# Will this change to a Trainium2 kernel pass its check?

The kernel runs 3 model parts in a row (loftr, citri, dsdec) on the 8 cores of one Trainium2 chip. It is written with Tile and Bass and kept as a source tree under src/, which a build step joins into one file. The check builds it, runs it in the instruction-level simulator with the race detector on, and compares the outputs with a reference. The source before the change passes.

## The change

~~~diff
--- a/src/common/arena.py
+++ b/src/common/arena.py
@@ -14,7 +14,7 @@
     ("ident", [128, 128], BF), ("ones5", [128, 128], BF), ("ones10", [128, 128], BF), ("ones11", [128, 128], BF),
     ("e0", [128, 182], BF), ("edge", [128, 4], F32), ("eps", [128, 2], F32), ("brow", [128, 4, 512], BF),
     ("vr1", [8, 128], BF), ("vr1b", [20, 128], BF), ("vc1", [128, 28], F32), ("vr2", [88, 128], BF), ("vr2b", [57, 128], BF), ("vc2", [128, 145], F32),
-    ("vr3", [32, 128], BF), ("vc3", [128, 32], F32), ("turn", [64, 64], BF), ("gc", [6, 512], BF), ("cs", [64, 2], F32), ("csb", [64, 2], BF),
+    ("vr3", [32, 128], BF), ("vc3", [128, 32], F32), ("turn", [64, 64], BF), ("dbgt", [2, 72], BF), ("gc", [6, 512], BF), ("cs", [64, 2], F32), ("csb", [64, 2], BF),
 ]
 ACT1 = [
     ("x", [128, 2, 512], BF), ("xh", [128, 2, 512], BF), ("st1", [128, 2, 6], F32), ("mv1", [128, 2, 2], F32), ("rs1", [128, 2], F32),
--- a/src/common/exchange.py
+++ b/src/common/exchange.py
@@ -65,4 +65,18 @@
     order = mybir.DependencyInfo(mybir.DependencyClass.Sync, mybir.DependencyReason.DATA)
     k.tc.add_manual_dep(store.ins, send.ins.name, order, reason="behind the send")
     k.tc.no_sync_barrier()
+def debug(k, dbg, loc):
+    pool = k.nc.gpsimd
+    for arm in pool.switch_core_id(n=CHIP_ARMS):
+        rank = arm.logical % 8
+        if rank:
+            pool.remote_sem_update(remote_sem=dbg[rank], local_sem=loc, **target(arm, 0))
+            pool.wait_ge(loc, engines(arm))
+            for j in range(1, 8):
+                pool.nop().then_inc(dbg[j], engines(BY_CORE[j]))
+def debug_wait(k, dbg, engine, e):
+    for j in range(1, 8):
+        engine.wait_ge(dbg[j], engines(BY_CORE[j]))
+        c = 4 * j + 32 * e
+        engine.dma_start(out=k.a.dbgt[:, c:c + 4], in_=k.a.dbgt[:, 64:68]).then_inc(k.small[4], 16)
 
--- a/src/schedule.py
+++ b/src/schedule.py
@@ -15,7 +15,7 @@
     return k.tc.tile_critical(name=f"section{i}", done=done)
 def first(k):
     with section(k, 0, "01234567", "ident ones5 ones10 ones11 e0 eps edge x vr1 vr1b brow vc1 xh st1 mv1 rs1 hT neg ek kk vv qT sn sd wk wv wq wo "
-                 "vr2 vr2b vc2 gl vr3 gc csb", (0, 4, k.a.ssend[:])):
+                 "vr2 vr2b vc2 gl vr3 gc csb dbgt", (0, 4, k.a.ssend[:])):
         load.start(k)
         n = consts.fixed(k, START)
         k.nc.tensor.wait_ge(k.dve, 1)
@@ -35,13 +35,20 @@
         n = consts.means(k, n)
         n = state.blank(k, n)
         consts.warm(k, 3, 24)
+        k.nc.vector.memset(k.a.dbgt[:], 0.0).then_inc(k.dve, 1)
+        n = n._replace(dve=n.dve + 1)
+        k.dbg = [[k.tc.alloc_semaphore(f"dbg{e}_{j}", fresh=True) for j in range(8)] for e in range(2)]
+        k.loc = [k.tc.alloc_semaphore(f"dloc{e}") for e in range(2)]
+        k.nc.gpsimd.wait_ge(k.mark[0], 4)
+        exchange.debug(k, k.dbg[0], k.loc[0])
         close(k, n, k.fin[0])
     return n
 def second(k, n):
     a = k.a
     with section(k, 1, "01234567", "ident e0 ones5 ones10 eps edge sall sn sd qT neg mixT x brow wo x1b mu1 c1 c1q rs2 h2 gb1 vc1 vc2 diag wmup hid1 wmdown wup "
-                 "wdown wsq wex y0c y0o vr3 vc3 csb cs turn ub mu2 c2 c2q rs3 gb2 hid2 wq3 wkv wuk lat0 lat1 lat2 lat3 lat4 lat5 rot qs qpad latz PT",
+                 "wdown wsq wex y0c y0o vr3 vc3 csb cs turn ub mu2 c2 c2q rs3 gb2 hid2 wq3 wkv wuk lat0 lat1 lat2 lat3 lat4 lat5 rot qs qpad latz PT dbgt",
                  (11, 1, a.h3[:])):
+        exchange.debug_wait(k, k.dbg[0], k.nc.sync, 0)
         stream.behind(k, 1)
         n = load3.columns(k, n)
         n = mlp.bias(k, n)
@@ -79,9 +86,12 @@
         close(k, n, k.fin[7])
     k.tc.no_sync_barrier()
     ffn.parts(k, n)
-    with section(k, 8, "01234567", "ident ones5 y0o vc2 hid2 precv wdown yT ysum ysb wsq wuk wukT lat0 lat1 lat2 latT", (1, 3, a.e2s[:])):
+    with section(k, 8, "01234567", "ident ones5 y0o vc2 hid2 precv wdown yT ysum ysb wsq wuk wukT lat0 lat1 lat2 latT dbgt", (1, 3, a.e2s[:])):
         n = ffn.down(k, n)
         n = gate.squeeze(k, n, k.mark[1])
+        k.nc.gpsimd.wait_ge(k.mark[1], 3)
+        exchange.debug(k, k.dbg[1], k.loc[1])
+        exchange.debug_wait(k, k.dbg[1], k.nc.sync, 1)
         n = cache.keys(k, n)
         n = cache.latents(k, n, 0, ((3, 5, 7), (4, 6, 1)), ((k.act, n.act), (k.dve, n.dve)))
         consts.warm(k, 0, 20)
@@ -176,6 +186,7 @@
     with section(k, 6, "014", "hidall wdown3 fall fs xn y2T y2r ident"):
         n = d = ffn3.down(k, n)
         final.send(k, d)
+        k.nc.gpsimd.wait_ge(k.small[4], 240)
         k.nc.gpsimd.wait_ge(k.sent[3], 48)
         n = final.total(k, n)
         close(k, n, k.fin[6])
~~~

## Review

The diff adds fourteen DMA increments of 16 to k.small[4] in debug_wait and one wait for 240 in section 6. From that name: which lines of src/ name k.small, or set, increment, wait on or clear it?

~~~text
$ grep -rnE 'small\b' src
src/citri/load.py:9:    consts.rows(k.nc.sync, k.small[1], k.a.vr2, [k.ins["citri_taps0"]])
src/citri/load.py:10:    consts.rows(k.nc.sync, k.small[2], k.a.vr2b, [k.ins["citri_" + v] for v in ("g_a0", "b_a0", "b_up0", "b_down0", "b_sq0", "b_ex0", "ls0")])
src/citri/load.py:12:    k.nc.tensor.wait_ge(k.small[1], 16)
src/citri/load.py:16:    k.nc.tensor.wait_ge(k.small[2], 112)
src/schedule.py:119:        n = latent.run(k, n, k.small[10])
src/schedule.py:134:        n = attend.context(k, n, k.small[10])
src/common/consts.py:32:    engine.dma_start(out=k.a.edge[:], in_=masks[bass.ds(pid, 1), :, :].rearrange("o p f -> (o p) f")).then_inc(k.small[4], 16)
src/common/kernel.py:14:        self.small = [tc.alloc_semaphore(f"small{i}") for i in range(13)]
src/loftr/norm.py:7:    nc.vector.wait_ge(k.small[5 + t], (16, 48)[t])
src/loftr/norm.py:38:    nc.tensor.wait_ge(k.small[0], 32)
src/loftr/query.py:8:    nc.tensor.wait_ge(k.small[7], 96)
src/loftr/kv.py:7:    for i, (w, sem, bank) in enumerate(((a.wk, k.small[8], KEYS[t]), (a.wv, k.small[9], VALUES[t]))):
src/loftr/kv.py:18:    k.nc.vector.wait_ge(k.small[4], 16)
src/loftr/kv.py:34:    nc.scalar.wait_ge(k.small[4], 16)
src/loftr/load.py:15:        sp.dma_start(out=a.x[first:first + n, tile, :], in_=x[bass.ds(at, n), :]).then_inc(k.small[5 + tile], 16)
src/loftr/load.py:16:    sp.nop().then_inc(k.small[11], 1)
src/loftr/load.py:18:    consts.rows(act, k.small[0], a.vr1, [ins["loftr_g_a"], ins["loftr_b_a"]])
src/loftr/load.py:20:    for i, (sem, w, b) in enumerate(((k.small[8], "w_k", "b_k"), (k.small[9], "w_v", "b_v"))):
src/loftr/load.py:21:        act.wait_ge(k.small[11], i)
src/loftr/load.py:27:    bias(sp, k.small[7], 2, "b_q")
src/loftr/load.py:28:    bias(sp, k.small[7], 3, "b_o")
src/loftr/load.py:29:    consts.rows(sp, k.small[7], a.vr1b, [ins["loftr_" + v] for v in ("g_m", "b_m", "b_mup", "b_mdown")])
src/loftr/load.py:30:    sp.wait_ge(k.small[9], 32)
src/loftr/load.py:35:    k.nc.tensor.wait_ge(k.small[7], 96)
src/dsdec/query.py:37:    nc.tensor.wait_ge(k.small[12], 16)
src/dsdec/load.py:6:    consts.rows(sp, k.small[3], a.vr3, [ins["dsdec_g_a"], ins["dsdec_g_m"]])
src/dsdec/load.py:7:    sp.dma_start(out=a.gc[:], in_=ins["dsdec_g_c"].rearrange("(o c) -> o c", o=1).broadcast_to([6, 512])).then_inc(k.small[3], 16)
src/dsdec/load.py:10:            sp.dma_start(out=a.csb[32 * h:32 * h + 32, i:i + 1], in_=ins[name].rearrange("o c -> c o")).then_inc(k.small[3], 16)
src/dsdec/load.py:12:    k.nc.tensor.wait_ge(k.small[3], 112)
src/dsdec/load.py:20:    nc.vector.wait_ge(k.small[3], 112)
src/dsdec/load.py:48:    k.nc.scalar.dma_start(out=k.a.wkv[:], in_=k.ins["dsdec_w_kv"].rearrange("(b p) c -> p b c", p=128)).then_inc(k.small[12], 16)
~~~

The grep showed one other increment of small[4], 16 at consts.py:32, which with fourteen times 16 from the diff makes 240, and waits for 16 at kv.py:18 and 34. Those waits might be met by debug copies. From the exchange hunk: what do target, engines, BY_CORE and the existing sends in exchange.py do, and which semaphores do they move?

~~~text
$ cat -n src/common/exchange.py | sed -n '1,70p'
1	from concourse import mybir
2	from concourse.libnrt import ArmIdentity
3	from concourse.replica_groups import get_dma_mask_from_physical
4	CHIP_ARMS = 128
5	EVERY = [list(range(8))]
6	def broadcast(tc, *moves):
7	    with tc.collective(replica_groups=EVERY, shared_outs=[dst for dst, _, _ in moves], sems=len(moves)) as cc:
8	        incs = [cc.remote_dma_broadcast_einops(dst, src, remote_sem=recv, **pattern) for (dst, src, pattern), recv in zip(moves, cc.sems)]
9	        for (dst, _, _), recv, inc in zip(moves, cc.sems, incs):
10	            cc.wait_inc(recv, inc, acquire=[dst])
11	        return cc.last_trigger
12	GATHER = dict(repeat="R p f -> S p R f")
13	ARMS = 128
14	EVERY = [list(range(8))]
15	def broadcast(tc, *moves):
16	    with tc.collective(replica_groups=EVERY, shared_outs=[dst for dst, _, _ in moves], sems=len(moves)) as cc:
17	        incs = [cc.remote_dma_broadcast_einops(dst, src, remote_sem=recv, **pattern) for (dst, src, pattern), recv in zip(moves, cc.sems)]
18	        for (dst, _, _), recv, inc in zip(moves, cc.sems, incs):
19	            cc.wait_inc(recv, inc, acquire=[dst])
20	        return cc.last_trigger
21	GATHER = dict(repeat="R p f -> S p R f")
22	def target(arm, rank, arms):
23	    pa = arms[arm.logical - arm.logical % 8 + rank]
24	    return dict(pid=pa.pnc, routing_id=pa.rid, dma_engine_mask=get_dma_mask_from_physical(arm.pa.phys, pa.phys))
25	ARMS = [ArmIdentity(k, n=CHIP_ARMS) for k in range(CHIP_ARMS)]
26	BY_CORE = {arm.logical: arm for arm in ARMS}
27	def target(arm, rank):
28	    pa = BY_CORE[arm.logical - arm.logical % 8 + rank].pa
29	    return dict(pid=pa.pnc, routing_id=pa.rid, dma_engine_mask=get_dma_mask_from_physical(arm.pa.phys, pa.phys))
30	def engines(arm, rank=0):
31	    return bin(target(arm, rank)["dma_engine_mask"]).count("1")
32	def arrivals(count):
33	    (total,) = {sum(engines(BY_CORE[c + r]) for r in range(1, 8)) for c in range(0, CHIP_ARMS, 8)}
34	    return total * count
35	def to_rank0(k, places, ready, far, sent, ends=()):
36	    pool = k.nc.gpsimd
37	    for arm in pool.switch_core_id(n=CHIP_ARMS):
38	        rank = arm.logical % 8
39	        if rank:
40	            for sem, value in ready:
41	                pool.wait_ge(sem, value)
42	            for dst, src in places[rank]:
43	                pool.remote_dma(dst, src, remote_sem=far, local_sem=sent, **target(arm, 0))
44	            pool.nop().then_inc(far, arrivals(len(places[rank])))
45	            for sem, count in ends:
46	                pool.wait_ge(sem, engines(arm) * count)
47	def to_partner(k, credit, ready, count, dst, src, there):
48	    pool = k.nc.gpsimd
49	    for arm in pool.switch_core_id(n=CHIP_ARMS):
50	        other = target(arm, arm.logical % 8 ^ 1)
51	        assert engines(arm, arm.logical % 8 ^ 1) == 16
52	        if credit:
53	            pool.remote_sem_update(remote_sem=credit, local_sem=k.sent[3], **other)
54	            pool.wait_ge(credit, 16)
55	        pool.wait_ge(ready, count)
56	        pool.remote_dma(dst, src, remote_sem=there, local_sem=k.sent[3], **other)
57	def landed(k, every, far, count, own, mark):
58	    sp = k.nc.sync
59	    sp.clobber_nop([sp.lower_ap(every[:, :])])
60	    for sem, value in ((far, arrivals(count)), own):
61	        sp.wait_ge(sem, value)
62	    sp.nop().then_inc(mark, 1)
63	def store(k, every, out, send):
64	    store = k.nc.sync.dma_start(out=out[:, :], in_=every[:, :], cond=k.nc.sync.partition_id() == 0, max_dma_last_dim=512)
65	    order = mybir.DependencyInfo(mybir.DependencyClass.Sync, mybir.DependencyReason.DATA)
66	    k.tc.add_manual_dep(store.ins, send.ins.name, order, reason="behind the send")
67	    k.tc.no_sync_barrier()
~~~

The grep showed both consumers of the first small[4] increment in kv.py, at 18 and 34. From those lines: which engines wait there, what stands before and after, and which mark or dve count is raised behind the waits?

~~~text
$ cat -n src/loftr/kv.py | sed -n '1,60p'
1	from src.common.ops import AF, OP
2	from src.loftr.config import TILES
3	KEYS, VALUES = (2, 3), (6, 7)
4	def project(k, n, t, h):
5	    nc, a = k.nc, k.a
6	    first, m = TILES[t]
7	    for i, (w, sem, bank) in enumerate(((a.wk, k.small[8], KEYS[t]), (a.wv, k.small[9], VALUES[t]))):
8	        out = a.f32(bank)[:m, :]
9	        nc.tensor.wait_ge(sem, 32)
10	        nc.tensor.matmul(out, a.e0[:, 0:m], a.brow[:, i, :], start=True, stop=False)
11	        for b in range(4):
12	            if i == 0:
13	                nc.tensor.wait_ge(*((k.act, h.act - (3, 1)[t] + b) if b < 2 else (k.dve, h.dve - (3, 1)[t] + b - 2)))
14	            ins = nc.tensor.matmul(out, a.hT[:, b, first:first + m], w[:, b, :], start=False, stop=b == 3)
15	        ins.then_inc(k.pe, 1)
16	    return n._replace(pe=n.pe + 2)
17	def counts(k, n):
18	    k.nc.vector.wait_ge(k.small[4], 16)
19	    for t, (first, m) in enumerate(TILES):
20	        k.nc.vector.tensor_copy(k.a.vv[:m, t, :, 64:65], k.a.edge[:m, t:t + 1].unsqueeze(1).broadcast_to([m, 4, 1])).then_inc(k.dve, 1)
21	    return n._replace(dve=n.dve + 2)
22	def activate(k, n, t, pe):
23	    nc, a = k.nc, k.a
24	    first, m = TILES[t]
25	    p = a.f32(KEYS[t])[:m, :]
26	    nc.vector.wait_ge(k.pe, pe - 1)
27	    nc.vector.tensor_scalar(a.neg[:m, t, :], p, 0.0, None, OP.min).then_inc(k.dve, 1)
28	    nc.scalar.wait_ge(k.dve, n.dve + 1)
29	    nc.scalar.activation(out=a.ek[:m, t, :], in_=a.neg[:m, t, :], func=AF.Exp).then_inc(k.act, 1)
30	    nc.vector.wait_ge(k.act, n.act + 1)
31	    nc.vector.scalar_tensor_tensor(a.kk[:m, t, :], p, 0.0, a.ek[:m, t, :], OP.max, OP.add).then_inc(k.dve, 1)
32	    v = a.f32(VALUES[t])[:m, :].rearrange("p (g c) -> p g c", g=4)
33	    mask = a.edge[:m, t:t + 1]
34	    nc.scalar.wait_ge(k.small[4], 16)
35	    nc.scalar.wait_ge(k.pe, pe)
36	    nc.scalar.activation(out=a.vv[:m, t, :, 0:64], in_=v[:, :, 0:64], func=AF.Copy, scale=mask).then_inc(k.act, 1)
37	    nc.scalar.activation(out=a.vv[:m, t, :, 65:129], in_=v[:, :, 64:128], func=AF.Copy, scale=mask).then_inc(k.act, 1)
38	    return n._replace(act=n.act + 3, dve=n.dve + 2)
39	def state(k, n, mark):
40	    nc, a = k.nc, k.a
41	    nc.tensor.wait_ge(k.dve, n.dve)
42	    nc.tensor.wait_ge(k.act, n.act)
43	    for h in range(2):
44	        for g in (2 * h, 2 * h + 1):
45	            out = a.f32(h)[:, (g % 2) * 129:(g % 2) * 129 + 129]
46	            for t, (first, m) in enumerate(TILES):
47	                ins = nc.tensor.matmul(out, a.kk[:m, t, g * 128:g * 128 + 128], a.vv[:m, t, g, :], start=t == 0, stop=t == 1)
48	        ins.then_inc(k.pe, 1)
49	        p = a.f32(h)[:, 0:258].rearrange("p (g c) -> p g c", g=2)
50	        nc.scalar.wait_ge(k.pe, n.pe + h + 1)
51	        nc.scalar.activation(out=a.ssend[0:64, 2 * h:2 * h + 2, :], in_=p[0:64, :, 0:65], func=AF.Copy).then_inc(mark, 1)
52	        nc.vector.wait_ge(k.pe, n.pe + h + 1)
53	        nc.vector.tensor_copy(a.ssend[64:128, 2 * h:2 * h + 2, :], p[64:128, :, 64:129]).then_inc(mark, 1)
54	    return n._replace(pe=n.pe + 2)
~~~

Those lines showed kv.py:51 and 53 raising mark, in both h rounds, while to_rank0 in exchange.py, like debug in the diff, puts its waits and its work under if rank, which rank 0 skips. So rank 0's sync queue may copy before its own kv waits. From the schedule hunks: what do section, done and close do, and what orders section 0 before section 1 on sync?

~~~text
$ cat -n src/schedule.py | sed -n '1,80p'
1	from src.citri import conv, ffn, gate
2	from src.citri import load as load2
3	from src.citri import norm as norm2
4	from src.citri import out as out2
5	from src.common import consts, exchange, softmax, stream
6	from src.common.kernel import CLOSERS, START, close
7	from src.dsdec import attend, cache, final, latent
8	from src.dsdec import ffn as ffn3
9	from src.dsdec import load as load3
10	from src.dsdec import query as query3
11	from src.dsdec.config import SCALE
12	from src.loftr import kv, load, mlp, norm, oproj, out, query, state
13	def section(k, i, banks, names, *ready, rows=None):
14	    done = {(k.fin[i], CLOSERS): k.a.pick(names, banks) + ([rows[:, :]] if rows else [])} | {(k.mark[m], value): [tensor] for m, value, tensor in ready}
15	    return k.tc.tile_critical(name=f"section{i}", done=done)
16	def first(k):
17	    with section(k, 0, "01234567", "ident ones5 ones10 ones11 e0 eps edge x vr1 vr1b brow vc1 xh st1 mv1 rs1 hT neg ek kk vv qT sn sd wk wv wq wo "
18	                 "vr2 vr2b vc2 gl vr3 gc csb", (0, 4, k.a.ssend[:])):
19	        load.start(k)
20	        n = consts.fixed(k, START)
21	        k.nc.tensor.wait_ge(k.dve, 1)
22	        consts.warm(k, 3, 60)
23	        n = h = norm.first(k, n)
24	        n = p = kv.project(k, n, 0, h)
25	        n = h = norm.second(k, n)
26	        n = kv.counts(k, n)
27	        n = kv.activate(k, n, 0, p.pe)
28	        n = p = kv.project(k, n, 1, h)
29	        n = kv.activate(k, n, 1, p.pe)
30	        n = kv.state(k, n, k.mark[0])
31	        n = query.project(k, n)
32	        n = load2.taps(k, n)
33	        n = load2.columns(k, n)
34	        n = load.columns(k, n)
35	        n = consts.means(k, n)
36	        n = state.blank(k, n)
37	        consts.warm(k, 3, 24)
38	        close(k, n, k.fin[0])
39	    return n
40	def second(k, n):
41	    a = k.a
42	    with section(k, 1, "01234567", "ident e0 ones5 ones10 eps edge sall sn sd qT neg mixT x brow wo x1b mu1 c1 c1q rs2 h2 gb1 vc1 vc2 diag wmup hid1 wmdown wup "
43	                 "wdown wsq wex y0c y0o vr3 vc3 csb cs turn ub mu2 c2 c2q rs3 gb2 hid2 wq3 wkv wuk lat0 lat1 lat2 lat3 lat4 lat5 rot qs qpad latz PT",
44	                 (11, 1, a.h3[:])):
45	        stream.behind(k, 1)
46	        n = load3.columns(k, n)
47	        n = mlp.bias(k, n)
48	        n = norm2.bias(k, n)
49	        n = conv.diagonals(k, n, range(8))
50	        n = state.total(k, n)
51	        n = query.mix(k, n)
52	        n = o = oproj.run(k, n)
53	        n = mlp.norm(k, n)
54	        n = mlp.up(k, n)
55	        n = load3.turn(k, n)
56	        n = mlp.down(k, n)
57	        stream.run(k, load.WMUP, load.weights(k, "w_mup", "w_mdown"))
58	        stream.run(k, load2.WUP, load2.second(k, o.pe))
59	        n = conv.edges(k, n)
60	        load3.latent(k)
61	        n = c = conv.run(k, n)
62	        n = r = out.turn(k, n)
63	        n = load3.blank(k, n)
64	        n = norm2.run(k, n, c.pe)
65	        k.nc.vector.wait_ge(k.dve, n.dve)
66	        k.nc.vector.nop().then_inc(k.mark[11], 1)
67	        n = ffn.up(k, n, True)
68	        stream.run(k, load3.WQ, load3.second(k))
69	        close(k, n, k.fin[1])
70	    k.tc.no_sync_barrier()
71	    return n, r
72	def half(k, n, r):
73	    a = k.a
74	    ffn.pair(k)
75	    with section(k, 7, "01234567", "y0r gb2 h3p hidp psend wup wdown"):
76	        n = ffn.up(k, n, False)
77	        n = out.copy(k, n, r.pe)
78	        n = ffn.partial(k, n)
79	        close(k, n, k.fin[7])
80	    k.tc.no_sync_barrier()
~~~

schedule.py:14 ties named tiles to fin[i] reaching CLOSERS, and in the diff section 1's body opens with debug_wait on sync, whose first instruction waits for dbg[1]; line 45 calls stream.behind, not printed yet. From those names and the earlier hit kernel.py:14: which engines does close raise fin on, and are small, mark and fin allocated without reuse?

~~~text
$ cat -n src/common/kernel.py | sed -n '1,60p'
1	from collections import namedtuple
2	from src.common.arena import Arena
3	from src.common.ops import BF
4	Counts = namedtuple("Counts", "pe act dve pool")
5	START = Counts(0, 0, 0, 0)
6	RING = 8
7	class Kernel:
8	    def __init__(self, tc, ins, outs):
9	        self.tc, self.nc, self.ins, self.outs = tc, tc.nc, ins, outs
10	        self.a = Arena(tc.nc)
11	        self.pe, self.act, self.dve, self.pool = (tc.alloc_semaphore(f"at_{n}") for n in Counts._fields)
12	        self.ring = [tc.alloc_semaphore(f"ring{i}") for i in range(RING)]
13	        self.go = tc.alloc_semaphore("go")
14	        self.small = [tc.alloc_semaphore(f"small{i}") for i in range(13)]
15	        self.fin = [tc.alloc_semaphore(f"fin{i}") for i in range(10)]
16	        self.far = [tc.alloc_semaphore(f"far{i}", fresh=True) for i in range(3)]
17	        self.sent = [tc.alloc_semaphore(f"sent{i}") for i in range(4)]
18	        self.credit, *self.pair = (tc.alloc_semaphore(f"pair{i}", fresh=True) for i in range(3))
19	        self.own = [tc.alloc_semaphore(f"own{i}") for i in range(2)]
20	        self.y0 = tc.nc.dram_tensor("y0_every", [1280, 512], BF)
21	        self.y1 = tc.nc.dram_tensor("y1_every", [1024, 1024], BF)
22	        self.mark = [tc.alloc_semaphore(f"mark{i}") for i in range(14)]
23	def close(k, n, fin):
24	    nc = k.nc
25	    for engine, sem, count in ((nc.tensor, k.pe, n.pe), (nc.scalar, k.act, n.act), (nc.vector, k.dve, n.dve), (nc.gpsimd, k.pool, n.pool)):
26	        engine.wait_ge(sem, count)
27	        engine.nop().then_inc(fin, 1)
28	CLOSERS = 4
~~~

The small grep placed the first increment at consts.py:32, by an engine passed as argument. From that hit: which branch or loop surrounds the edge copy, and on what queue may it sit?

~~~text
$ cat -n src/common/consts.py | sed -n '1,60p'
1	import concourse.bass as bass
2	import numpy as np
3	from src.common.ops import AF, OP
4	from src.loftr.config import ROWS
5	def fixed(k, n):
6	    nc, a = k.nc, k.a
7	    for t, v in ((a.ones5[:], 1 / 512), (a.brow[:], 0.0), (a.e0[:], 0.0)):
8	        nc.vector.memset(t, v).then_inc(k.dve, 1)
9	    nc.vector.wait_ge(k.dve, n.dve + 3)
10	    for t, v in ((a.e0[0:1, :], 1.0), (a.eps[:, 0:1], 1e-5), (a.eps[:, 1:2], 1e-6)):
11	        nc.vector.memset(t, v).then_inc(k.dve, 1)
12	    nc.gpsimd.memset(a.ident[:], 0.0).then_inc(k.pool, 1)
13	    nc.gpsimd.wait_ge(k.pool, n.pool + 1)
14	    nc.gpsimd.affine_select(out=a.ident[:], in_=a.ident[:], compare_op=OP.not_equal, fill=1.0, base=0, pattern=[[-1, 128]], channel_multiplier=1).then_inc(k.pool, 1)
15	    return n._replace(dve=n.dve + 6, pool=n.pool + 2)
16	def means(k, n):
17	    for t, v in ((k.a.ones10[:], 1 / 1024), (k.a.ones11[:], 1 / 2048)):
18	        k.nc.vector.memset(t, v).then_inc(k.dve, 1)
19	    return n._replace(dve=n.dve + 2)
20	def warm(k, bank, count):
21	    for i in range(count):
22	        k.nc.tensor.matmul(k.a.f32(bank)[:, 0:128], k.a.ones5[:], k.a.ones5[:], start=True, stop=True)
23	def edges(k, engine, pid):
24	    table = np.ones((8, 128, 4), np.float32)
25	    own = np.zeros(256, np.float32)
26	    for first, count, before, after in ROWS:
27	        own[first + before:first + count - after] = 1
28	    table[:, :, 0], table[:, :, 1] = own[:128], own[128:]
29	    table[0, :, 2] = 0
30	    table[7, :, 3] = 0
31	    masks = k.nc.inline_tensor(table, name="masks")
32	    engine.dma_start(out=k.a.edge[:], in_=masks[bass.ds(pid, 1), :, :].rearrange("o p f -> (o p) f")).then_inc(k.small[4], 16)
33	def rows(engine, sem, tile, vectors):
34	    at = 0
35	    for v in vectors:
36	        flat = v.rearrange("(r c) -> r c", c=128) if len(v.shape) == 1 else v.rearrange("j (b c) -> (j b) c", c=128)
37	        engine.dma_start(out=tile[at:at + flat.shape[0], :], in_=flat).then_inc(sem, 16)
38	        at += flat.shape[0]
39	def turn(k, n, rows, count, bank, out):
40	    nc, a = k.nc, k.a
41	    nc.tensor.transpose(a.bf(bank)[:, 0:count], rows[0:count, :], a.ident[0:count, 0:count]).then_inc(k.pe, 1)
42	    nc.scalar.wait_ge(k.pe, n.pe + 1)
43	    nc.scalar.activation(out=out, in_=a.bf(bank)[:, 0:count], func=AF.Copy).then_inc(k.act, 1)
44	    return n._replace(pe=n.pe + 1, act=n.act + 1)
~~~

close raises fin on tensor, scalar, vector and gpsimd after their last counts, and consts.py:32 showed one copy into edge that raises small[4] by 16; those lines did not show which queue. From schedule.py:15: where is tile_critical and its done argument defined, and where is alloc_semaphore's fresh argument defined?

~~~text
$ grep -rnE 'tile_critical|def alloc_semaphore|fresh' lib/concourse
(library or docs, not printed)
~~~

The grep pointed to lib/concourse/tile_rust.pyi, line 849 for tile_critical and lines 734-749 for alloc_semaphore with fresh. What do lines 849 onward say about which engines wait at the entry of a section for tiles of an earlier one, and what done changes in that?

~~~text
$ cat -n lib/concourse/tile_rust.pyi | sed -n '845,924p'
(library or docs, not printed)
~~~

The stub lines showed the tile_critical signature alone and nothing on entry waits. From the done argument at schedule.py:14: what do the pages in docs/ say of done, of tile_critical entry, and of fresh semaphores, and do they speak of waits placed per engine?

~~~text
$ grep -rnE 'done=|done\b.*tile_critical|tile_critical|fresh=True' docs
(library or docs, not printed)
~~~

The grep pointed to docs/trainium-docs/programming-models/02-tile.md, lines 118-160, for section entry and done, and line 86 for copies that signal a kernel semaphore. What do lines 118 onward say of how engines wait with done, counts from section entry, and left-out tiles?

~~~text
$ cat -n docs/trainium-docs/programming-models/02-tile.md | sed -n '116,176p'
(library or docs, not printed)
~~~

Those lines showed that, with done=, code after a section that depends on how its body used a listed tile waits for that tile's value, so sync's dbgt copies in section 1 wait for fin[0] at 4; the values in done= count from the section's entry. From the last schedule hunk: what order or barrier keeps section 6's gpsimd wait for 240 behind section 8's gpsimd work?

~~~text
$ cat -n src/schedule.py | sed -n '112,191p'
112	        stream.run(k, load3.WUV, load3.fourth(k))
113	        n = p = attend.pack(k, n)
114	        n = final.blank(k, n)
115	        k.nc.tensor.wait_ge(k.act, p.act)
116	        k.nc.tensor.wait_ge(k.dve, p.dve)
117	        n = a = attend.scores(k, n, 0, 1)
118	        n = b = attend.scores(k, n, 1, 1)
119	        n = latent.run(k, n, k.small[10])
120	        k.nc.tensor.wait_ge(k.dve, n.dve)
121	        n = c = attend.scores(k, n, 0, 0)
122	        n = d = attend.scores(k, n, 1, 0)
123	        shifted = []
124	        for t, counts in enumerate(((a.pe, c.pe), (b.pe, d.pe))):
125	            n = softmax.shift(k, n, attend.spans(k, t), k.a.smx[:, t, :], SCALE, counts)
126	            shifted.append(n.dve)
127	        scaled = []
128	        for t in range(2):
129	            n = w = attend.weights(k, n, t, shifted[t])
130	            n = softmax.divide(k, n, k.a.P[:, t, :], k.a.smx[:, t, :], w.act)
131	            scaled.append(n.dve)
132	        for t in range(2):
133	            n = attend.turn(k, n, t, scaled[t])
134	        n = attend.context(k, n, k.small[10])
135	        n = attend.mix(k, n, k.mark[4])
136	        close(k, n, k.fin[3])
137	    return n
138	def run(k):
139	    n = first(k)
140	    state.gather(k)
141	    stream.release(k)
142	    n, r = second(k, n)
143	    n = half(k, n, r)
144	    gate.gather(k)
145	    stream.release(k)
146	    with k.tc.tile_critical(name="rows", done={(k.mark[10], 1): [k.y0[:, :], k.a.y0r[:]]}):
147	        out.send(k, k.y0, k.far[0], k.sent[0])
148	        k.nc.gpsimd.nop().then_inc(k.mark[10], 1)
149	    n = third(k, n)
150	    query3.scatter(k)
151	    stream.release(k)
152	    with k.tc.tile_critical(name="rows", done={(k.mark[13], 1): [k.y1[:, :], k.a.y1r[:]]}):
153	        out2.send(k, k.y1, k.far[1], k.sent[1])
154	        k.nc.gpsimd.nop().then_inc(k.mark[13], 1)
155	    n = fourth(k, n)
156	    with k.tc.tile_critical(name="landed", done={(k.mark[8], 1): [k.y0[:, :], k.a.y0r[:]]}):
157	        out.keep(k, k.y0, k.own[0])
158	        exchange.landed(k, k.y0, k.far[0], 3, (k.own[0], 48), k.mark[8])
159	    sent = ffn3.gather_mix(k)
160	    exchange.store(k, k.y0, k.outs[0], sent)
161	    with section(k, 4, "4", "wo3 mixall y1r", (5, 1, k.a.os[:]), (9, 1, k.y1[:, :])):
162	        n = ffn3.oproj(k, n, k.mark[5])
163	        out2.keep(k, k.y1, k.own[1])
164	        exchange.landed(k, k.y1, k.far[1], 2, (k.own[1], 32), k.mark[9])
165	        close(k, n, k.fin[4])
166	    ffn3.gather_o(k)
167	    stream.release(k)
168	    with section(k, 5, "235", "oall x3 xn xnq vc3 xg2 ones11 eps r4 wgate wupg wdown3 gt ut tt", (6, 1, k.a.hid3[:])):
169	        stream.behind(k, 4)
170	        stream.run(k, load3.WDOWN, load3.sixth(k))
171	        n = ffn3.norm(k, n)
172	        n = ffn3.gate(k, n, k.mark[6])
173	        close(k, n, k.fin[5])
174	    sent = ffn3.gather_hidden(k)
175	    exchange.store(k, k.y1, k.outs[1], sent)
176	    with section(k, 6, "014", "hidall wdown3 fall fs xn y2T y2r ident"):
177	        n = d = ffn3.down(k, n)
178	        final.send(k, d)
179	        k.nc.gpsimd.wait_ge(k.sent[3], 48)
180	        n = final.total(k, n)
181	        close(k, n, k.fin[6])
182	    k.nc.scalar.dma_start(out=k.outs[2][:, :], in_=k.a.y2r[:])
~~~

run showed all sections traced in one order, section 6 directly behind exchange.store, whose exchange.py:67 sets a barrier; the listing to line 80 and the hunk at line 79 show section 8 in half, behind section 7 and ffn.parts. The diff puts dbgt among the arena's lists: how are lists placed, and what do dbgt's 144 bytes shift?

~~~text
$ cat -n src/common/arena.py | sed -n '1,80p'
1	from src.common.ops import BF, F32
2	BASE, END = 16640, 229344
3	BANKS = 8
4	def lay(base, *items):
5	    out = {}
6	    for name, shape, dtype in items:
7	        size = 4 if dtype == F32 else 2
8	        for n in shape[1:]:
9	            size *= n
10	        out[name] = (base, shape, dtype)
11	        base += -(-size // 32) * 32
12	    return out, base
13	CONST = [
14	    ("ident", [128, 128], BF), ("ones5", [128, 128], BF), ("ones10", [128, 128], BF), ("ones11", [128, 128], BF),
15	    ("e0", [128, 182], BF), ("edge", [128, 4], F32), ("eps", [128, 2], F32), ("brow", [128, 4, 512], BF),
16	    ("vr1", [8, 128], BF), ("vr1b", [20, 128], BF), ("vc1", [128, 28], F32), ("vr2", [88, 128], BF), ("vr2b", [57, 128], BF), ("vc2", [128, 145], F32),
17	    ("vr3", [32, 128], BF), ("vc3", [128, 32], F32), ("turn", [64, 64], BF), ("gc", [6, 512], BF), ("cs", [64, 2], F32), ("csb", [64, 2], BF),
18	]
19	ACT1 = [
20	    ("x", [128, 2, 512], BF), ("xh", [128, 2, 512], BF), ("st1", [128, 2, 6], F32), ("mv1", [128, 2, 2], F32), ("rs1", [128, 2], F32),
21	    ("hT", [128, 4, 182], BF), ("neg", [128, 2, 512], F32), ("ek", [128, 2, 512], BF), ("kk", [128, 2, 512], BF), ("vv", [128, 2, 4, 129], BF),
22	    ("ssend", [128, 4, 65], BF), ("sall", [128, 8, 260], BF), ("sn", [128, 4, 128], BF), ("sd", [128, 4, 128], BF),
23	    ("qT", [128, 4, 182], BF), ("mixT", [128, 4, 182], BF), ("x1b", [128, 4, 182], BF), ("c1", [128, 4, 182], BF), ("c1q", [128, 4, 182], BF),
24	    ("mu1", [128, 182], F32), ("rs2", [128, 182], F32), ("h2", [128, 4, 183], BF), ("gb1", [128, 8], F32), ("hid1", [128, 8, 182], BF),
25	]
26	KEEP = [("y0c", [128, 4, 182], BF), ("y0o", [128, 4, 160], BF), ("y0r", [128, 2, 512], BF)]
27	ACT2 = [
28	    ("ub", [128, 8, 128], BF), ("c2", [128, 8, 128], BF), ("c2q", [128, 8, 128], BF), ("mu2", [128, 128], F32), ("rs3", [128, 128], F32), ("h3", [128, 8, 129], BF), ("gb2", [128, 8], F32), ("h3p", [128, 8, 129], BF),
29	    ("hid2", [128, 8, 128], BF), ("hidp", [128, 8, 128], BF), ("precv", [128, 8, 128], BF), ("yT", [128, 8, 128], BF), ("ysum", [128, 8], F32), ("ysb", [128, 8], BF),
30	    ("e2s", [128, 73], BF), ("e2r", [128, 8, 73], BF), ("sq", [128, 4], F32), ("sqb", [128, 1], BF), ("gl", [128, 3, 8], F32),
31	    ("y1T", [128, 8, 128], BF), ("y1r", [128, 1024], BF),
32	]
33	ACT3 = [
34	    ("x3f", [128, 8, 48], F32), ("x3", [128, 8, 48], BF), ("x3q", [128, 8, 48], BF), ("xg", [128, 16, 48], BF), ("r3", [128, 48], F32), ("r3c", [48, 1], F32),
35	    ("qn", [128, 2, 48], BF), ("qr", [64, 2, 48], BF), ("qs", [128, 8, 10, 6], BF), ("qall", [128, 8, 10, 6], BF), ("qpad", [128, 5, 6, 32], BF),
36	    ("kvs", [48, 72], BF), ("kvall", [6, 8, 72], BF), ("latn", [6, 576], BF), ("lsq", [6, 4], F32), ("latz", [128, 6, 512], BF), ("krt", [64, 6], BF),
37	    ("P", [96, 2, 513], BF), ("smx", [96, 2, 8], F32), ("PT", [128, 2, 5, 96], BF), ("ctxT", [128, 4, 96], BF),
38	    ("y2T", [128, 16, 48], BF), ("y2r", [48, 2048], BF), ("rotT", [64, 6, 513], BF),
39	]
40	PSEND = [("psend", [128, 8, 128], BF)]
41	ACT3B = [
42	    ("mixs", [128, 16, 6], BF), ("mixall", [128, 8, 96], BF), ("os", [128, 2, 48], BF), ("oall", [128, 8, 96], BF),
43	    ("xn", [128, 16, 48], F32), ("xnq", [128, 16, 48], BF), ("xg2", [128, 16, 48], BF), ("r4", [128, 48], F32),
44	    ("gt", [128, 3, 48], F32), ("tt", [128, 3, 48], F32), ("ut", [128, 3, 48], F32), ("hid3", [128, 3, 48], BF), ("fs", [128, 96], BF),
45	]
46	W1 = [("wk", [128, 4, 512], BF), ("wv", [128, 4, 512], BF), ("wq", [128, 4, 512], BF), ("wo", [128, 4, 512], BF)]
47	W1B = [("wdown", [128, 8, 1024], BF)]
48	W1C = [("wo3", [128, 16, 256], BF), ("hidall", [128, 8, 144], BF), ("fall", [128, 8, 96], BF)]
49	W2 = [("wmup", [128, 4, 1024], BF), ("wmdown", [128, 8, 512], BF)]
50	W2B = [("wgate", [128, 16, 384], BF)]
51	W3 = [("wup", [128, 8, 1024], BF)]
52	W3B = [(f"wuv{b}", [128, 2048], BF) for b in range(4)]
53	W4 = [("wupg", [128, 16, 384], BF)]
54	DIAG = [("diag", [128, 8, 11, 128], BF)]
55	DIAGB = [("latT", [128, 6, 4, 513], BF)]
56	OWN = [("wq3", [128, 16, 384], BF), ("wsq", [128, 8, 128], BF), ("wex", [128, 1024], BF), *((f"lat{b}", [128, 4, 512], BF) for b in range(6)), ("rot", [128, 6, 4, 64], BF),
57	       ("wkv", [128, 16, 72], BF), ("wuk", [128, 4, 2, 128], BF), ("wukT", [128, 2, 512], BF)]
58	LATE = [("wdown3", [128, 24, 256], BF)]
59	def plan():
60	    spots, marks = {}, {}
61	    def put(mark, base, items, room=None):
62	        got, end = lay(base, *items)
63	        assert room is None or end <= base + room, (mark, end - base, room)
64	        spots.update(got)
65	        marks[mark] = end
66	        return end
67	    a = put("const", BASE, CONST)
68	    b = max(put("act1", a, ACT1), put("act3", a, ACT3))
69	    put("psend", a, PSEND)
70	    c = put("keep", b, KEEP)
71	    d = put("act2", c, ACT2)
72	    put("act3b", c, ACT3B, 12832)
73	    e = put("w1", d, W1)
74	    put("w1b", d, W1B, e - d)
75	    put("w1c", d, W1C, e - d)
76	    f = put("w2", e, W2)
77	    put("w2b", e, W2B, f - e)
78	    h = put("w3", f, W3)
79	    put("w3b", f, W3B, h - f)
80	    f = put("w4", h, W4)
~~~

The diff puts dbgt in CONST, which arena.py's plan lays first: 144 bytes rounded to 160, shifting the lists behind it equally; plan beyond line 80 was not shown, so the end limit stays open. The fresh semaphore limit stays open too. Does the check agree that the small[4] waits and the debug signals are ordered?

## Verdict

1. The change adds dbgt, cross-core debug signals in sections 0 and 8, and fourteen sync copies that raise small[4], which was raised at consts.py:32 alone.
2. The heaviest risk is the waits for 16 at kv.py:18 and 34, which a debug copy could meet, most of all on rank 0, whose gpsimd has no work in the signal arm. Section 0 lists dbgt under fin[0], so Tile adds to sync's copies a wait for fin[0] at 4. close raises it on vector and scalar behind those waits, so the race is closed.
3. The wait for 240 is 16 + 14 * 16, so it needs every copy.
4. Copies read columns 64 to 67 and write 4 to 31 and 36 to 63 of 72. The memset covers the tile and close waits for it. No overlap or unwritten read remains.
5. On rank 0 remote signals raise dbg[j]; other ranks raise it themselves by the same engine counts. kv.py:51 and 53 raise mark[0] four times without section 1, so no cycle forms. Section 6 follows the barrier at exchange.py:67. Section 8's mark[1] producers were not read and stay open; the listed value 3 makes a shortfall unlikely.
6. dbgt adds 160 bytes to CONST. Lines after arena.py:80 and the limit on fresh semaphores stay open, and likely leave room.

Forecast: passes.

## The check

~~~text
tile_stack_loftr_citri_dsdec.py: 34 modules, 1520 lines
Relative error of output 0 in the simulator: 2.718e-03
Relative error of output 1 in the simulator: 3.220e-03
Relative error of output 2 in the simulator: 4.538e-03
1 passed
~~~

## What the pass rests on

The check agreed: the changed kernel passed, so the small[4] waits and debug signals drew no race report. The run does not show why. From schedule.py:14: which indices of k.mark does src/ use, so that dbgt could be given a value other than fin[0], and is any index free?

~~~text
$ grep -rnE 'mark\[|\([0-9]+, [0-9]+, (k\.)?a\.' src
src/citri/ffn.py:7:    with k.tc.tile_critical(name="pair", done={(k.mark[7], 1): [k.a.h3[:], k.a.h3p[:]]}):
src/citri/ffn.py:8:        exchange.to_partner(k, k.credit, k.mark[11], 1, k.a.h3p[:], k.a.h3[:], k.pair[0])
src/citri/ffn.py:9:        k.nc.gpsimd.nop().then_inc(k.mark[7], 1)
src/citri/ffn.py:12:    with k.tc.tile_critical(name="parts", done={(k.mark[12], 1): [k.a.psend[:], k.a.precv[:]]}):
src/citri/ffn.py:14:        k.nc.gpsimd.nop().then_inc(k.mark[12], 1)
src/schedule.py:14:    done = {(k.fin[i], CLOSERS): k.a.pick(names, banks) + ([rows[:, :]] if rows else [])} | {(k.mark[m], value): [tensor] for m, value, tensor in ready}
src/schedule.py:18:                 "vr2 vr2b vc2 gl vr3 gc csb dbgt", (0, 4, k.a.ssend[:])):
src/schedule.py:30:        n = kv.state(k, n, k.mark[0])
src/schedule.py:42:        k.nc.gpsimd.wait_ge(k.mark[0], 4)
src/schedule.py:50:                 (11, 1, a.h3[:])):
src/schedule.py:73:        k.nc.vector.nop().then_inc(k.mark[11], 1)
src/schedule.py:89:    with section(k, 8, "01234567", "ident ones5 y0o vc2 hid2 precv wdown yT ysum ysb wsq wuk wukT lat0 lat1 lat2 latT dbgt", (1, 3, a.e2s[:])):
src/schedule.py:91:        n = gate.squeeze(k, n, k.mark[1])
src/schedule.py:92:        k.nc.gpsimd.wait_ge(k.mark[1], 3)
src/schedule.py:103:                 "wgate wupg lat3 lat4 lat5", (2, 1, a.kvs[:]), (3, 2, a.qs[:])):
src/schedule.py:111:        n = q = query3.project(k, n, k.mark[2])
src/schedule.py:112:        n = query3.absorb(k, n, k.mark[3])
src/schedule.py:114:        n = cache.latents(k, n, 3, ((2, 3, 4), (5, 6, 0)), ((k.act, q.act), (k.dve, q.dve), (k.mark[2], 1), (k.mark[3], 2)))
src/schedule.py:120:    with section(k, 3, "01234567", "ident eps qall qpad kvall latn lsq gc krt turn latT rotT latz P smx PT lat0 lat1 lat2 lat3 lat4 lat5 ctxT wuv0 wuv1 wuv2 wuv3 wo3 wupg fall", (4, 1, k.a.mixs[:])):
src/schedule.py:145:        n = attend.mix(k, n, k.mark[4])
src/schedule.py:156:    with k.tc.tile_critical(name="rows", done={(k.mark[10], 1): [k.y0[:, :], k.a.y0r[:]]}):
src/schedule.py:158:        k.nc.gpsimd.nop().then_inc(k.mark[10], 1)
src/schedule.py:162:    with k.tc.tile_critical(name="rows", done={(k.mark[13], 1): [k.y1[:, :], k.a.y1r[:]]}):
src/schedule.py:164:        k.nc.gpsimd.nop().then_inc(k.mark[13], 1)
src/schedule.py:166:    with k.tc.tile_critical(name="landed", done={(k.mark[8], 1): [k.y0[:, :], k.a.y0r[:]]}):
src/schedule.py:168:        exchange.landed(k, k.y0, k.far[0], 3, (k.own[0], 48), k.mark[8])
src/schedule.py:171:    with section(k, 4, "4", "wo3 mixall y1r", (5, 1, k.a.os[:]), (9, 1, k.y1[:, :])):
src/schedule.py:172:        n = ffn3.oproj(k, n, k.mark[5])
src/schedule.py:174:        exchange.landed(k, k.y1, k.far[1], 2, (k.own[1], 32), k.mark[9])
src/schedule.py:178:    with section(k, 5, "235", "oall x3 xn xnq vc3 xg2 ones11 eps r4 wgate wupg wdown3 gt ut tt", (6, 1, k.a.hid3[:])):
src/schedule.py:182:        n = ffn3.gate(k, n, k.mark[6])
~~~

schedule.py:140-142 put state.gather and stream.release between the first two sections. From those calls: which waits, increments and copies does src/common/stream.py place on sync, and could one of them order rank 0's sync behind its kv waits even without fin[0]?

~~~text
$ grep -rnE . src/common/stream.py
1:from src.common.kernel import RING
2:def run(k, first, loads):
3:    sp = k.nc.sync
4:    for i, (out, src, credits) in enumerate(loads, first):
5:        if i >= RING:
6:            sp.wait_ge(k.ring[i % RING], 16 * (i // RING))
7:        for sem, value in credits:
8:            sp.wait_ge(sem, value)
9:        sp.dma_start(out=out, in_=src).then_inc(k.ring[i % RING], 16)
10:def wait(engine, k, i):
11:    engine.wait_ge(k.ring[i % RING], 16 * (i // RING + 1))
12:def release(k):
13:    k.tc.no_sync_barrier()
14:    k.nc.gpsimd.nop().then_inc(k.go, 1)
15:    k.tc.no_sync_barrier()
16:def behind(k, i):
17:    k.nc.sync.wait_ge(k.go, i)
~~~

The small grep printed parts of src/loftr/load.py, among them sync's copy at line 15, its nop at 16 and its wait at 30. From those hits: which queue carries the edge copy, where does sync stand when section 0's loads are issued, and does sync wait for any compute engine there?

~~~text
$ cat -n src/loftr/load.py | sed -n '1,50p'
1	import concourse.bass as bass
2	from src.citri import load as citri
3	from src.common import consts, stream
4	from src.dsdec import load as dsdec
5	WQ, WO, WMUP, WMDOWN = range(4)
6	def weights(k, *names):
7	    tiles = dict(w_k=k.a.wk, w_v=k.a.wv, w_q=k.a.wq, w_o=k.a.wo, w_mup=k.a.wmup, w_mdown=k.a.wmdown)
8	    return [(tiles[name][:], k.ins["loftr_" + name].rearrange("(b p) c -> p b c", p=128), ()) for name in names]
9	def start(k):
10	    a, ins, sp, act = k.a, k.ins, k.nc.sync, k.nc.scalar
11	    x, pid = ins["loftr_x"], sp.partition_id()
12	    def bias(engine, sem, i, name):
13	        engine.dma_start(out=a.brow[0:1, i, :], in_=ins["loftr_" + name].rearrange("(o c) -> o c", o=1)).then_inc(sem, 16)
14	    for at, tile, first, n in ((pid * 116 + 90, 0, 0, 128), ((pid * 12 + 91) % 96, 1, 0, 5), (pid * 12, 1, 5, 17), (pid * 32 + 1024, 1, 22, 32)):
15	        sp.dma_start(out=a.x[first:first + n, tile, :], in_=x[bass.ds(at, n), :]).then_inc(k.small[5 + tile], 16)
16	    sp.nop().then_inc(k.small[11], 1)
17	    consts.edges(k, sp, pid)
18	    consts.rows(act, k.small[0], a.vr1, [ins["loftr_g_a"], ins["loftr_b_a"]])
19	    act.wait_ge(k.dve, 2)
20	    for i, (sem, w, b) in enumerate(((k.small[8], "w_k", "b_k"), (k.small[9], "w_v", "b_v"))):
21	        act.wait_ge(k.small[11], i)
22	        ((out, src, _),) = weights(k, w)
23	        act.dma_start(out=out, in_=src).then_inc(sem, 16)
24	        bias(act, sem, i, b)
25	    act.preload_act_table_set("natural_log_exp_and_others")
26	    sp.wait_ge(k.dve, 2)
27	    bias(sp, k.small[7], 2, "b_q")
28	    bias(sp, k.small[7], 3, "b_o")
29	    consts.rows(sp, k.small[7], a.vr1b, [ins["loftr_" + v] for v in ("g_m", "b_m", "b_mup", "b_mdown")])
30	    sp.wait_ge(k.small[9], 32)
31	    stream.run(k, WQ, weights(k, "w_q", "w_o"))
32	    citri.vectors(k)
33	    dsdec.vectors(k)
34	def columns(k, n):
35	    k.nc.tensor.wait_ge(k.small[7], 96)
36	    return consts.turn(k, n, k.a.vr1b, 20, 6, k.a.vc1[:, 8:28])
~~~

mark[0] to mark[13] all appear in the printed lines, so index 14 would need a new semaphore. stream.py:16-17 orders sync by go, but debug_wait stands before behind. load.py:17 puts the edge copy on sync, whose waits there name dve at 2 and small[9] at 32. Does rank 0 race when dbgt's copies lose the wait for fin[0]?

dbgt stands under fin[0], so Tile makes sync's first debug copies wait until vector and scalar have closed section 0, behind their waits for small[4] at 16. The patch lists dbgt under a new mark[14], raised by its memset, moved to the start of section 0. Memory stays ordered, but on rank 0 sync then follows the memset and signals from other cores. Debug increments are unordered with its own waits at kv.py:18 and 34, so the race detector should report a semaphore race.

~~~diff
--- a/src/common/kernel.py
+++ b/src/common/kernel.py
@@ -19,7 +19,7 @@
         self.own = [tc.alloc_semaphore(f"own{i}") for i in range(2)]
         self.y0 = tc.nc.dram_tensor("y0_every", [1280, 512], BF)
         self.y1 = tc.nc.dram_tensor("y1_every", [1024, 1024], BF)
-        self.mark = [tc.alloc_semaphore(f"mark{i}") for i in range(14)]
+        self.mark = [tc.alloc_semaphore(f"mark{i}") for i in range(15)]
 def close(k, n, fin):
     nc = k.nc
     for engine, sem, count in ((nc.tensor, k.pe, n.pe), (nc.scalar, k.act, n.act), (nc.vector, k.dve, n.dve), (nc.gpsimd, k.pool, n.pool)):
--- a/src/schedule.py
+++ b/src/schedule.py
@@ -15,8 +15,9 @@
     return k.tc.tile_critical(name=f"section{i}", done=done)
 def first(k):
     with section(k, 0, "01234567", "ident ones5 ones10 ones11 e0 eps edge x vr1 vr1b brow vc1 xh st1 mv1 rs1 hT neg ek kk vv qT sn sd wk wv wq wo "
-                 "vr2 vr2b vc2 gl vr3 gc csb dbgt", (0, 4, k.a.ssend[:])):
+                 "vr2 vr2b vc2 gl vr3 gc csb", (0, 4, k.a.ssend[:]), (14, 1, k.a.dbgt[:])):
         load.start(k)
+        k.nc.vector.memset(k.a.dbgt[:], 0.0).then_inc(k.mark[14], 1)
         n = consts.fixed(k, START)
         k.nc.tensor.wait_ge(k.dve, 1)
         consts.warm(k, 3, 60)
@@ -35,8 +36,6 @@
         n = consts.means(k, n)
         n = state.blank(k, n)
         consts.warm(k, 3, 24)
-        k.nc.vector.memset(k.a.dbgt[:], 0.0).then_inc(k.dve, 1)
-        n = n._replace(dve=n.dve + 1)
         k.dbg = [[k.tc.alloc_semaphore(f"dbg{e}_{j}", fresh=True) for j in range(8)] for e in range(2)]
         k.loc = [k.tc.alloc_semaphore(f"dloc{e}") for e in range(2)]
         k.nc.gpsimd.wait_ge(k.mark[0], 4)
~~~

The build should succeed, and the run should stop with a SemaphoreRace on small4, likely in worker 1, which is core 0, between a debug copy's increment on sync's queue and the wait for 16 at kv.py:18.

~~~text
tile_stack_loftr_citri_dsdec.py: 34 modules, 1519 lines
E   concourse.bass_interp.WorkerRaceCondition: Worker process crashed during simulation: 1 (exit code 1)
E   Worker 1 raised bass_rust.SemaphoreRace: SP (I-1739) increments semaphore 118:small4 from 16 to 32 and is not ordered after DVE (I-445)'s wait for it >= 16, which can be met by SP (I-243) (incremented it to 16) and also by this update: on hardware the wait may pass after either.
1 failed
~~~

## Why

In the passing version section 0 lists dbgt under fin[0] at 4. 02-tile.md states that, with done=, code after a section that depends on how its body used a listed tile waits for that tile's value. Sync's debug copies in section 1 read dbgt, which section 0 clears, and close raises fin[0] on vector and scalar behind their waits for small[4] at 16. The patch listed dbgt under mark[14] and moved its memset forward; worker 1 then raised SemaphoreRace on small4, SP's increment to 32 against DVE's wait. That run changed listing and memset together and does not test scalar's wait. In these versions the check passed where every further increment of small[4], if any, was ordered after the waits for 16, and failed where one was not ordered after vector's.

Read before the verdict: src/common/exchange.py:1-70, src/loftr/kv.py:1-60, src/schedule.py:1-80, src/common/kernel.py:1-60, src/common/consts.py:1-60, lib/concourse/tile_rust.pyi:845-924, docs/trainium-docs/programming-models/02-tile.md:116-176, src/schedule.py:112-191, src/common/arena.py:1-80.
